# Will this change to a Trainium2 kernel pass its check?

The kernel runs 3 model parts in a row (lintf, moonenc, read2) on the 8 cores of one Trainium2 chip. It is written with Tile and Bass and kept as a source tree under src/, which a build step joins into one file. The check builds it, runs it in the instruction-level simulator with the race detector on, and compares the outputs with a reference. The source before the change passes.

## The change

~~~diff
--- a/src/lintf/program.py
+++ b/src/lintf/program.py
@@ -1,7 +1,6 @@
 from src.common import banks, exchange, warm
 from src.common.names import AF
-from src.lintf import late, merge, mix, mlp, norm1, project
-from src.lintf.config import LATE_WINDOWS
+from src.lintf import merge, mix, mlp, norm1, project
 from src.moonenc import program as moonenc
 from src.moonenc.project import tables
 from src.read2 import fill
@@ -77,9 +76,7 @@
     tables(K)
     moonenc.prepare(K)
     K.act.preload_act_table(AF.Gelu_apprx_tanh)
-    spin(4, 2)
-    fill.window(K, WINDOWS["h"])
-    fill.wait_all(K, K.pe, WINDOWS["h"].stop)
+    spin(4, 12)
     mlp.up(K, 0)
     mlp.up(K, 1)
     for i in (0, 1):
@@ -96,8 +93,7 @@
     K.act.preload_act_table(AF.Exp)
     mlp.bias(K)
     mlp.total(K, 0)
-    K.pe.wait_ge(K.lm.pa, 2)
-    late.window(K, LATE_WINDOWS[0])
+    fill.window(K, WINDOWS["part"])
     for p in (1, 2, 3):
         mlp.total(K, p)
 
--- a/src/moonenc/program.py
+++ b/src/moonenc/program.py
@@ -20,6 +20,7 @@
     K.pool.sem_inc(T.vec, 1)
     for e in (K.pe, K.act, K.dve):
         e.wait_ge(T.vec, 6)
+    fill.wait_all(K, K.pe, WINDOWS["part"].stop)
     for l in range(2):
         if l == 0:
             x, moved = lintf_mlp.result(K)
@@ -28,7 +29,8 @@
             normed.centered(K, mlp.result(K), T.dvA, T.poA, C.DV_A)
         project.scaled(K, l)
         if l == 0:
-            spin(4, 5)
+            late.window(K, LC.LATE_WINDOWS[0])
+            spin(4, 2)
         else:
             fill.turns(K, WINDOWS["norm1"])
             spin(2, 1)
@@ -41,16 +43,16 @@
         project.turn_by_position(K, l)
         if l == 0:
             late.window(K, LC.LATE_WINDOWS[1])
+            fill.window(K, WINDOWS["qkv0"])
             late.send(K, 0)
             late.wait_all(K, K.pe, LC.LATE_WINDOWS[1].stop)
+            fill.wait_all(K, K.pe, WINDOWS["qkv0"].stop)
         else:
             fill.free(K)
             fill.out(K, WINDOWS["norm1"], "dve")
             K.pe.wait_ge(T.acC, C.AC_C)
             fill.window(K, WINDOWS["qkv1"])
-            K.pe.wait_ge(T.acA, project.base_ac(l) + C.AC_A)
-            fill.window(K, WINDOWS["v1"])
-            fill.wait_all(K, K.pe, WINDOWS["v1"].stop)
+            fill.wait_all(K, K.pe, WINDOWS["qkv1"].stop)
         attend.run(K, l)
         if l == 0:
             late.window(K, LC.LATE_WINDOWS[2])
@@ -60,9 +62,11 @@
             late.wait_all(K, K.pe, 12)
         else:
             late.total(K, 1)
+            fill.window(K, WINDOWS["mix1"])
             mlp.merge(K, l, lambda: (fill.turns(K, WINDOWS["second1"]), spin(5, 3)))
             fill.out(K, WINDOWS["second1"], "act")
             fill.out(K, WINDOWS["second1"], "dve")
+            fill.wait_all(K, K.pe, WINDOWS["mix1"].stop)
         mlp.hidden(K, l)
         fill.wait_all(K, K.pe, WINDOWS["second1" if l else "mix0"].stop)
         mlp.second(K, l)
--- a/src/order.py
+++ b/src/order.py
@@ -5,11 +5,11 @@
 )
 OWN = ("l.xo", "m.cos", "m.sin")
 REST = (
-    ("lm", "land_mix", 16), ("lm", "out_mix", 16), "r.tab0",
-    ("lm", "land_h3", 16), ("lm", "out_h", 64), "m.wq0", "m.wk0", "m.wv0", "m.up00", "m.up01", "m.b_up0",
+    ("lm", "land_mix", 16), ("lm", "out_mix", 16), "m.up00", "m.up01", "m.b_up0",
+    ("lm", "land_h3", 16), ("lm", "out_h", 64), "r.tab0", "m.wq0", "m.wk0", "m.wv0",
     ("lm", "land_p3", 16), ("lm", "out_p", 64), "m.wo0", "r.tab1",
-    ("mm", "land_qkv0", 16), ("mm", "out_qkv0", 32), "m.dn00", "m.dn01", "r.tab2",
-    ("mm", "land_mix0", 16), ("mm", "out_mix0", 16), "m.wq1", "m.wk1", "m.wv1", "r.tab3",
+    ("mm", "land_qkv0", 16), ("mm", "out_qkv0", 32), "m.dn00", "m.dn01", "m.wq1", "m.wk1", "m.wv1",
+    ("mm", "land_mix0", 16), ("mm", "out_mix0", 16), "r.tab2", "r.tab3",
     ("mm", "peC", 4), "m.wo1", ("mm", "peC", 9), "m.up10", "m.up11", "m.b_up1",
     ("mm", "land_qkv1", 16), ("mm", "out_qkv1", 32), "m.dn10", "m.dn11", "r.g_m", "r.g_out", "r.tab4",
     ("mm", "land_mix1", 16), ("mm", "out_mix1", 16), "r.gate", "r.up", "r.wd", "r.tab5",
--- a/src/read2/config.py
+++ b/src/read2/config.py
@@ -2,17 +2,18 @@
 KB, KP = 6, 96
 GROUPS, TILES = 6, 8
 HALF = 288
-SLOT = (2, 1, 3, 0, 4, 5)
+SLOT = (1, 2, 3, 0, 4, 5)
 _WINDOWS = {
-    "h": ((5, "dve"), (6, "dve"), (7, "dve"), (4, "act")),
+    "part": ((5, "act"), (6, "dve"), (3, "act"), (6, "dve")),
+    "qkv0": ((1, "act"),),
     "mix0": ((2, "dve"),),
     "norm1": ((5, "dve"), (6, "dve")),
-    "qkv1": ((7, "act"), (0, "dve"), (1, "act")),
-    "v1": ((4, "dve"),),
+    "qkv1": ((7, "act"), (0, "dve"), (1, "act"), (7, "dve"), (0, "act")),
+    "mix1": ((4, "dve"),),
     "second1": ((7, "act"), (0, "dve")),
-    "h1": ((5, "act"), (7, "dve"), (6, "act"), (4, "dve"), (3, "act"), (2, "dve"), (5, "dve")),
-    "pt": ((6, "act"), (7, "dve"), (3, "act"), (2, "dve")),
-    "h2": ((6, "act"), (4, "dve"), (5, "act"), (7, "dve"), (3, "act"), (6, "dve")),
+    "h1": ((5, "act"), (7, "act"), (6, "act"), (4, "dve"), (5, "dve"), (7, "dve")),
+    "pt": ((6, "act"), (7, "dve"), (3, "act"), (7, "dve")),
+    "h2": ((6, "act"), (4, "dve"), (5, "act"), (7, "dve")),
 }
 _BLOCKS = [(g, b) for g in range(6) for b in range(4)]
 UNITS = _BLOCKS[:12] + [(0, 4), (1, 4), (2, 4)] + _BLOCKS[12:16] + [(3, 4)] + _BLOCKS[16:20] + [(4, 4)] + _BLOCKS[20:] + [(5, 4)]
~~~

## Review

The change moves fill windows, shuffles the order of loads and changes SLOT. How does fill.py place its units in banks, guard them with waits and count its increments?

~~~text
$ cat -n src/read2/fill.py | sed -n '1,46p'
1	from src.common import banks, gaps, mm
2	from src.common.names import AF, P
3	from src.common.stream import RING
4	from src.read2 import config as C
5	from src.order import N
6	def wait_all(K, engine, units):
7	    engine.wait_ge(K.rm.fd, gaps.count(C.FILL, units, "dve"))
8	    engine.wait_ge(K.rm.fa, gaps.count(C.FILL, units, "act"))
9	def free(K):
10	    K.pool.wait_ge(K.lm.out_b, 16 * 2)
11	    K.pool.sem_inc(K.mm.vec, 1)
12	    for e in (K.act, K.dve):
13	        e.wait_ge(K.mm.vec, 7)
14	def turns(K, units):
15	    pe, R = K.pe, K.r
16	    for u in units:
17	        g, b = C.UNITS[u]
18	        for w in gaps.before(C.FILL, u):
19	            by = C.FILL[w][1]
20	            pe.wait_ge(K.rm.fd if by == "dve" else K.rm.fa, gaps.count(C.FILL, w + 1, by))
21	        load = N[f"r.tab{g}"]
22	        pe.wait_ge(K.ring[load % RING], 16 * (load // RING + 1))
23	        out = banks.half(K.pairs, C.FILL[u][0])
24	        if b < 4:
25	            pairs = [(out[:, t * P : (t + 1) * P], R.tab[:, g * C.TILES + t, b * P : (b + 1) * P]) for t in range(C.TILES)]
26	        else:
27	            pairs = [(out[64 * (t // 4) : 64 * (t // 4) + 64, (t % 4) * P : (t % 4 + 1) * P], R.tab[:, g * C.TILES + t, 512:]) for t in range(C.TILES)]
28	        mm.turn(pe, K.c.ident, pairs).then_inc(K.rm.fp, 1)
29	def out(K, units, engine):
30	    R = K.r
31	    for u in units:
32	        if C.FILL[u][1] != engine:
33	            continue
34	        g, b = C.UNITS[u]
35	        src = banks.half(K.pairs, C.FILL[u][0])
36	        dst, src = (R.tabT[:, C.SLOT[g], b, :], src) if b < 4 else (R.tab4[:, g, :], src[:, :512])
37	        if engine == "dve":
38	            K.dve.wait_ge(K.rm.fp, u + 1)
39	            K.dve.tensor_copy(dst, src).then_inc(K.rm.fd, 1)
40	        else:
41	            K.act.wait_ge(K.rm.fp, u + 1)
42	            K.act.activation(dst, src, AF.Copy).then_inc(K.rm.fa, 1)
43	def window(K, units):
44	    turns(K, units)
45	    out(K, units, "act")
46	    out(K, units, "dve")
~~~

fill.turns reads the SBUF tables R.tab per group g, waits ring semaphores of load r.tab{g}, writes the banks.half view of a bank (1024 columns for b < 4, 512 for b = 4); fill.out copies into tabT at SLOT[g], or into tab4 for b = 4; fill.free gates act and dve on lm.out_b. What bytes do tabT, tab4 and tab occupy in read2/plan.py?

~~~text
$ cat -n src/read2/plan.py | sed -n '1,61p'
1	from src.common.arena import ZONES, Zone
2	from src.common.names import BF, F32, P
3	from src.read2.config import D, GROUPS, HID, KB, KP, OWN, TILES
4	class Plan:
5	    READOUT = ("stA", "pkA", "finA", "h2T", "pr", "pT", "o", "pack", "raw", "nm", "al", "gs", "stat", "cf", "cs", "small", "wide", "mixer", "fin")
6	    def __init__(self, nc, y):
7	        z = Zone(nc, "read", "r")
8	        self.gu = z.put("gu", [KP, KB, 2 * HID], BF)
9	        self.wd = z.put("wd", [KP, 2, D], BF)
10	        self.gain = z.put("gain", [OWN, 2, D], BF)
11	        self.h1A = z.put("h1A", [P, D], BF)
12	        self.ptA = z.put("ptA", [P, D], BF)
13	        self.h2A = z.put("h2A", [P, D], BF)
14	        self.rsA = z.put("rsA", [P, 2], F32)
15	        self.rmsA = z.put("rmsA", [P, 1], F32)
16	        self.stA = z.put("stA", [OWN, 8, 2], F32)
17	        self.tab = Zone(nc, "table", "r").put("tab", [P, GROUPS * TILES, D], BF)
18	        span = sum(ZONES[n][1] for n in ("mlp", "qkv", "x", "norm"))
19	        self.tabT = Zone(nc, "mlp", "r", span=span).put("tabT", [P, GROUPS, 4, 1024], BF)
20	        z = Zone(nc, "wo", "r")
21	        self.tab4 = z.put("tab4", [P, GROUPS, 512], BF)
22	        self.pkA = z.put("pkA", [P, D], BF)
23	        self.finA = z.put("finA", [P, D], BF)
24	        self.y = y[:OWN]
25	        z = Zone(nc, "turnw", "r")
26	        self.h1 = z.put("h1", [OWN, D], BF)
27	        self.hT = z.put("hT", [KP, KB, P], BF)
28	        self.th = z.put("th", [P, HID], F32)
29	        self.hid = z.put("hid", [P, HID], BF)
30	        self.hidT = z.put("hidT", [KP, 2, P], BF)
31	        self.part = z.put("part", [P, D], BF)
32	        self.h2 = z.put("h2", [OWN, D], BF)
33	        self.h2T = z.put("h2T", [P, 5, P], BF)
34	        self.pr = z.put("pr", [P, 2, 1024], BF)
35	        self.pT = z.put("pT", [P, 2, TILES, P], BF)
36	        self.o = z.put("o", [P, 2, D // 2], F32)
37	        self.pack = z.put("pack", [P, D], BF)
38	        self.st = z.put("st", [OWN, 2, 6], F32)
39	        self.mv = z.put("mv", [OWN, 2], F32)
40	        self.ms = z.put("ms", [OWN, 1], F32)
41	        self.rstd = z.put("rstd", [OWN, 1], F32)
42	        self.rs = z.put("rs", [OWN, 2], F32)
43	        self.raw = z.put("raw", [P, 8], F32)
44	        self.nm = z.put("nm", [P, 8], F32)
45	        self.al = z.put("al", [P, 8], F32)
46	        self.gs = z.put("gs", [P, 8], F32)
47	        self.stat = z.put("stat", [P, 2], F32)
48	        self.cf = z.put("cf", [OWN, 8], F32)
49	        self.cs = z.put("cs", [OWN, 8], F32)
50	        self.small = z.put("small", [OWN, 8], F32)
51	        self.wide = z.put("wide", [OWN, 8, OWN], BF)
52	        self.mixer = z.put("mixer", [P, OWN], BF)
53	        self.fin = z.put("fin", [OWN, D], BF)
54	NAMES = ("pe", "ac", "dv", "po", "fp", "fd", "fa", "sc", "mx", "ex", "tn", "ev", "va", "tot", "acc", "peC", "acC", "dvC", "sent")
55	LANDS = ("h1", "rs", "pt0", "pt1", "h2", "rms", "st", "pk0", "pk1", "fin", "y0", "y1")
56	class Marks:
57	    def __init__(self, tc):
58	        for n in NAMES:
59	            setattr(self, n, tc.alloc_semaphore("r_" + n))
60	        for n in LANDS:
61	            setattr(self, "land_" + n, tc.alloc_semaphore("r_land_" + n, fresh=True))
~~~

r.tabT is laid over the zones mlp, qkv, x and norm; r.tab4 lies at the start of zone wo. What tiles does lintf/plan.py place there, and at which offsets?

~~~text
$ cat -n src/lintf/plan.py | sed -n '1,53p'
1	from src.common.arena import Zone
2	from src.common.names import BF, F32, P
3	from src.lintf.config import NEXT
4	class Plan:
5	    def __init__(self, nc):
6	        def zone(name):
7	            return Zone(nc, name, "l")
8	        self.x = zone("x").put("x", [P, 6, 1024], BF)
9	        self.xh = zone("hid").put("xh", [P, 3, 1024], BF)
10	        z = zone("read")
11	        self.x2s = [z.put("x2" + n, [96, NEXT], BF) for n in ("hi", "lo")]
12	        self.hT = zone("norm").put("hT", [P, 8, 768], BF)
13	        z = zone("qkv")
14	        self.wq, self.wk, self.wv = (z.put(n, [P, 8, P], BF) for n in ("wq", "wk", "wv"))
15	        self.wo = zone("wo").put("wo", [P, 8, 1024], BF)
16	        z = zone("mlp")
17	        self.wd = z.put("wd", [P, 4, 1024], BF)
18	        self.wu = z.put("wu", [P, 8, 512], BF)
19	        self.h2A = zone("x").put("h2A", [P, 6144], BF)
20	        self.got = zone("norm").put("got", [P, 6, 1024], BF)
21	        self.hid = zone("hid").put("hid", [P, 4, 768], BF)
22	        self.part = zone("wo").put("part", [P, 6, 1024], BF)
23	        z = zone("keep")
24	        self.qT = z.put("qT", [P, 768], BF)
25	        self.kT = z.put("kT", [P, 768], BF)
26	        self.e = z.put("e", [P, 2, 384], F32)
27	        self.xh2 = z.put("xh2", [96, 1024], BF, at=3072)
28	        z.at = 6144
29	        self.ktok = z.put("ktok", [P, 5, P], BF)
30	        self.va = z.put("va", [P, 6, 2, 65], BF)
31	        self.A = z.put("A", [P, 2, 6, P], BF)
32	        self.state = z.put("state", [P, 5, 130], BF)
33	        self.mix = z.put("mix", [P, 6, P], BF)
34	        self.mixT = z.put("mixT", [P, 8, 6, 16], BF)
35	        self.mixA = z.put("mixA", [P, 8, 96], BF)
36	        self.xo = z.put("xo", [97, 1024], BF)
37	        self.h2 = z.put("h2", [P, 6, 8, 16], BF)
38	        z.at = 21696
39	        self.x2 = z.put("x2", [96, 1024], F32)
40	        self.y = z.put("y", [96, 1024], BF)
41	        self.st = z.put("st", [P, 2, 2, 6], F32)
42	        self.mv = z.put("mv", [P, 6, 2], F32)
43	        self.rstd = z.put("rstd", [P, 6], F32)
44	        self.nmr = z.put("nmr", [P, 3], F32)
45	        self.den = z.put("den", [P, 6, 2], F32)
46	NAMES = ("two", "pe1", "ac1", "dv1", "po1", "pe2", "ac2", "dv2", "pe3", "ac3", "dv3", "po3", "up", "hid", "dn", "pd", "pa", "sm", "bp", "bd", "ba", "bs", "y", "ready", "out_ready", "out_mix", "out_h", "out_p", "out_b")
47	LANDS = ("mix", "h0", "h1", "h2", "h3", "p0", "p1", "p2", "p3", "b0", "b1")
48	class Marks:
49	    def __init__(self, tc):
50	        for n in NAMES:
51	            setattr(self, n, tc.alloc_semaphore("l_" + n, fresh=n == "ready"))
52	        for n in LANDS:
53	            setattr(self, "land_" + n, tc.alloc_semaphore("l_land_" + n, fresh=True))
~~~

The two plans show r.tabT laid over the zones mlp, qkv, x and norm, where lintf puts wd, wu, the q, k, v weights, x, h2A, hT and got; r.tab4 lies at the start of zone wo, where lintf puts wo and part. Which offsets and sizes do the zones have?

~~~text
$ cat -n src/common/arena.py | sed -n '1,24p'
1	ZONES = {}
2	BASE = 16512
3	def _lay(sizes):
4	    at = BASE
5	    for name, size in sizes:
6	        ZONES[name] = (at, size)
7	        at += size
8	_lay([("const", 6656), ("turnw", 37440), ("table", 55296), ("read", 13120),
9	      ("wo", 16384), ("mlp", 16384), ("qkv", 8192), ("x", 12288), ("norm", 12288), ("hid", 6144), ("keep", 28256)])
10	END = max(a + n for a, n in ZONES.values())
11	class Zone:
12	    def __init__(self, nc, zone, layer, span=None):
13	        self.nc, self.layer, (self.start, self.size) = nc, layer, ZONES[zone]
14	        self.size = span or self.size
15	        self.at = 0
16	    def put(self, name, shape, dtype, at=None):
17	        at = self.at if at is None else at
18	        n = 1
19	        for d in shape[1:]:
20	            n *= d
21	        n *= 4 if "32" in str(dtype) else 2
22	        assert at % 32 == 0 and at + n <= self.size, (name, at, n, self.size)
23	        self.at = at + (n + 31) // 32 * 32
24	        return self.nc.alloc_sbuf_tensor_at(f"{self.layer}_{name}", list(shape), dtype, offset=self.start + at)
~~~

Zone mlp is 16384 bytes and tabT spans 49152, so a slot is 8192 bytes: slot 0 is wd, slot 1 wu, slot 2 zone qkv, slot 3 the head of x. The change sends table 0 into wu. What stands ahead of and behind each window on the engines in moonenc/program.py?

~~~text
$ cat -n src/moonenc/program.py | sed -n '1,68p'
1	from src.common import banks, warm
2	from src.lintf import config as LC
3	from src.lintf import late
4	from src.lintf import mlp as lintf_mlp
5	from src.moonenc import attend, mlp, normed, project
6	from src.moonenc import config as C
7	from src.read2 import fill
8	from src.read2.config import WINDOWS
9	def prepare(K):
10	    K.pool.memset(K.m.hM[96:, 3, :], 1.0).then_inc(K.mm.vec, 1)
11	    for n, t in enumerate((K.m.qT, K.m.kT)):
12	        K.pool.wait_ge(K.mm.vec, 3 + n)
13	        K.pool.memset(t[:], 0.0).then_inc(K.mm.vec, 1)
14	def run(K):
15	    M, T = K.m, K.mm
16	    def spin(bank, count):
17	        warm.spin(K.pe, K.c.ident, banks.bank(K.pairs, bank), count)
18	    for n, sends in (("ready", 1), ("mix", 1), ("h", 4)):
19	        K.pool.wait_ge(getattr(K.lm, "out_" + n), 16 * sends)
20	    K.pool.sem_inc(T.vec, 1)
21	    for e in (K.pe, K.act, K.dve):
22	        e.wait_ge(T.vec, 6)
23	    for l in range(2):
24	        if l == 0:
25	            x, moved = lintf_mlp.result(K)
26	            normed.centered(K, [(x, (K.lm.sm, 1))], T.dvA, T.poA, 0, moved)
27	        else:
28	            normed.centered(K, mlp.result(K), T.dvA, T.poA, C.DV_A)
29	        project.scaled(K, l)
30	        if l == 0:
31	            spin(4, 5)
32	        else:
33	            fill.turns(K, WINDOWS["norm1"])
34	            spin(2, 1)
35	        ready = [(T.dvA, 3)] if l == 0 else [(T.dvA, C.DV_A + 4), (T.acA, C.AC_A + 1)]
36	        normed.turned(K, M.hT, C.GAIN + 2 * l, 0, T.peA, T.acA, l * C.PE_A, *ready)
37	        if l:
38	            mlp.kept(K)
39	        spin(2 if l else 4, 2)
40	        project.sums(K, l)
41	        project.turn_by_position(K, l)
42	        if l == 0:
43	            late.window(K, LC.LATE_WINDOWS[1])
44	            late.send(K, 0)
45	            late.wait_all(K, K.pe, LC.LATE_WINDOWS[1].stop)
46	        else:
47	            fill.free(K)
48	            fill.out(K, WINDOWS["norm1"], "dve")
49	            K.pe.wait_ge(T.acC, C.AC_C)
50	            fill.window(K, WINDOWS["qkv1"])
51	            K.pe.wait_ge(T.acA, project.base_ac(l) + C.AC_A)
52	            fill.window(K, WINDOWS["v1"])
53	            fill.wait_all(K, K.pe, WINDOWS["v1"].stop)
54	        attend.run(K, l)
55	        if l == 0:
56	            late.window(K, LC.LATE_WINDOWS[2])
57	            fill.window(K, WINDOWS["mix0"])
58	            mlp.merge(K, l, lambda: (late.window(K, LC.LATE_WINDOWS[3]), spin(0, 5), fill.wait_all(K, K.pe, WINDOWS["mix0"].stop)))
59	            late.send(K, 1)
60	            late.wait_all(K, K.pe, 12)
61	        else:
62	            late.total(K, 1)
63	            mlp.merge(K, l, lambda: (fill.turns(K, WINDOWS["second1"]), spin(5, 3)))
64	            fill.out(K, WINDOWS["second1"], "act")
65	            fill.out(K, WINDOWS["second1"], "dve")
66	        mlp.hidden(K, l)
67	        fill.wait_all(K, K.pe, WINDOWS["second1" if l else "mix0"].stop)
68	        mlp.second(K, l)
~~~

The old order has fill.window(h) before mlp.up, and qkv1, v1, second1 in moonenc. Units shift: part is units 0 to 3, qkv0 unit 4, qkv1 units 8 to 12, mix1 unit 13. What does lintf/program.py run after line 80, with late windows and waits?

~~~text
$ cat -n src/lintf/program.py | sed -n '78,102p'
78	    moonenc.prepare(K)
79	    K.act.preload_act_table(AF.Gelu_apprx_tanh)
80	    spin(4, 2)
81	    fill.window(K, WINDOWS["h"])
82	    fill.wait_all(K, K.pe, WINDOWS["h"].stop)
83	    mlp.up(K, 0)
84	    mlp.up(K, 1)
85	    for i in (0, 1):
86	        mlp.down(K, i)
87	    mlp.send(K, 0)
88	    mlp.up(K, 2)
89	    mlp.up(K, 3)
90	    for i in (2, 3):
91	        mlp.down(K, i)
92	    mlp.send(K, 1)
93	    for i in (4, 5):
94	        mlp.down(K, i)
95	        mlp.send(K, i - 2)
96	    K.act.preload_act_table(AF.Exp)
97	    mlp.bias(K)
98	    mlp.total(K, 0)
99	    K.pe.wait_ge(K.lm.pa, 2)
100	    late.window(K, LATE_WINDOWS[0])
101	    for p in (1, 2, 3):
102	        mlp.total(K, p)
~~~

The programs show that mlp.up, mlp.total and mlp.bias surround the new part window. Which banks, semaphores and tiles do those functions of lintf/mlp.py use, and in what engine order?

~~~text
$ cat -n src/lintf/mlp.py | sed -n '1,78p'
1	from src.common import banks, exchange, mm
2	from src.common.names import AF, OP, P
3	from src.common.stream import RING
4	from src.lintf import config as C
5	from src.order import N
6	DOWN = (7, 0, 1)
7	def up(K, p):
8	    pe, act, L, M, c = K.pe, K.act, K.l, K.lm, K.c.cols
9	    i, n = C.PIECES[p]
10	    if p == 0:
11	        for load in (N["l.wu0"], N["l.wu1"]):
12	            pe.wait_ge(K.ring[load % RING], 16 * (load // RING + 1))
13	    pe.wait_ge(getattr(M, f"land_h{p}"), 16)
14	    rows = L.h2A[:, 1024 * i : 1024 * (i + n)].rearrange("p (s i j r) -> p j i s r", s=8, i=n, j=8)
15	    for g in (2 * p, 2 * p + 1):
16	        if g >= 3:
17	            pe.wait_ge(M.hid, 2 * (g - 3) + 2)
18	        acc = banks.bank(K.pairs, 4 + g % 3)
19	        for k in range(2):
20	            m = 2 * (g % 2) + k
21	            out = acc[:, k * n * P : (k + 1) * n * P].rearrange("p (i s r) -> p i s r", i=n, r=16)
22	            last = mm.chain(pe, out, [(L.wu[:, j, :].rearrange("p (c m) -> p m c", m=4)[:, m, :], rows[:, j]) for j in range(8)])
23	        last.then_inc(M.up, 1)
24	        act.wait_ge(K.vec, 5)
25	        act.wait_ge(M.up, g + 1)
26	        for k in range(2):
27	            m = 2 * (g % 2) + k
28	            src = acc[:, k * n * P : (k + 1) * n * P]
29	            act.activation(L.hid[:, m, i * P : (i + n) * P], src, AF.Gelu_apprx_tanh, bias=c[:, C.B_UP + m : C.B_UP + m + 1]).then_inc(M.hid, 1)
30	def down(K, i):
31	    pe, act, dve, L, M = K.pe, K.act, K.dve, K.l, K.lm
32	    if i == 0:
33	        pe.wait_ge(K.ring[N["l.wd"] % RING], 16 * (N["l.wd"] // RING + 1))
34	    pe.wait_ge(M.hid, 4 * sum(first <= i for first, _ in C.PIECES))
35	    if i in (1, 2):
36	        pe.wait_ge(M.ac3, 4 + i)
37	    if i >= 3:
38	        pe.wait_ge(M.pd if i % 2 else M.pa, (i - 3) // 2 + 1)
39	    acc = banks.bank(K.pairs, DOWN[i % 3])[:, : C.NEXT]
40	    mm.chain(pe, acc, [(L.hid[:, m, i * P : (i + 1) * P], L.wd[:, m, : C.NEXT]) for m in range(4)]).then_inc(M.dn, 1)
41	    if i % 2 == 0:
42	        dve.wait_ge(M.dn, i + 1)
43	        dve.tensor_copy(L.part[:, i, : C.NEXT], acc).then_inc(M.pd, 1)
44	    else:
45	        act.wait_ge(M.dn, i + 1)
46	        act.activation(L.part[:, i, : C.NEXT], acc, AF.Copy).then_inc(M.pa, 1)
47	def send(K, p):
48	    pool, L, M = K.pool, K.l, K.lm
49	    i, n = C.SENDS[p]
50	    pool.wait_ge(M.pd, (i + n + 1) // 2)
51	    pool.wait_ge(M.pa, (i + n) // 2)
52	    dst, src = L.got[:, i : i + n, : C.NEXT], L.part[:, i : i + n, : C.NEXT]
53	    exchange.scatter(pool, dst, src, getattr(M, f"land_p{p}"), M.out_p, "R (S r) i c -> S (R r) i c", r=16)
54	def bias(K):
55	    pe, M, c = K.pe, K.lm, K.c
56	    pe.wait_ge(K.ring[N["l.b_mdown"] % RING], 16 * (N["l.b_mdown"] // RING + 1))
57	    pe.wait_ge(M.dv3, 10)
58	    pe.wait_ge(M.ac3, 4)
59	    row = slice(C.ROW_D, C.ROW_D + 1)
60	    pe.wait_ge(M.two, 2)
61	    pairs = [(c.ones[row, :96], c.rows[row, : C.NEXT])] + [(c.ident[:96, :96], x[:]) for x in K.l.x2s]
62	    mm.chain(pe, banks.bank(K.pairs, 2)[:96, : C.NEXT], pairs, stop=False)
63	def total(K, p):
64	    pe, L, M = K.pe, K.l, K.lm
65	    i0, n = C.SENDS[p]
66	    pe.wait_ge(getattr(M, f"land_p{p}"), 16)
67	    last = p == len(C.SENDS) - 1
68	    pairs = [(K.c.pick[:, 80 - 16 * i : 176 - 16 * i], L.got[:, i, : C.NEXT]) for i in range(i0, i0 + n)]
69	    m = mm.chain(pe, banks.bank(K.pairs, 2)[:96, : C.NEXT], pairs, start=False, stop=last)
70	    if last:
71	        m.then_inc(M.sm, 1)
72	def result(K):
73	    act, L, M = K.act, K.l, K.lm
74	    acc = banks.bank(K.pairs, 2)[:96, : C.NEXT]
75	    def moved(semaphore, count):
76	        act.wait_ge(semaphore, count)
77	        act.activation(L.y[:, : C.NEXT], acc, AF.Copy).then_inc(M.y, 1)
78	    return acc, moved
~~~

The sum of bank 2 in mlp.total stays open over p 0 to 3, down uses banks 7, 0 and 1, up banks 4 to 6. Pool waits for pd and pa in lintf mlp.send before the vec increment to 6 that PE awaits. Which banks, semaphores and waits does moonenc/project.py use around the moved late window zero and the new qkv0 window?

~~~text
$ cat -n src/moonenc/project.py | sed -n '1,63p'
1	from src.common import banks, exchange
2	from src.common.names import AF, OP
3	from src.common.stream import RING
4	from src.moonenc import config as C
5	from src.moonenc import normed
6	from src.order import N
7	def tables(K):
8	    pool, c, M = K.pool, K.c, K.mm
9	    for n in ("cos", "sin"):
10	        pool.wait_ge(K.ring[N["m." + n] % RING], 16 * (N["m." + n] // RING + 1))
11	    pool.tensor_scalar(c.turn[:, 0], c.turn_raw[:], C.SCALE, None, OP.mult).then_inc(M.vec, 1)
12	    pool.tensor_copy(c.turn[:, 1], c.turn_raw[:]).then_inc(M.vec, 1)
13	def base_ac(l):
14	    return l * (C.AC_A + 1)
15	def scaled(K, l):
16	    pool, M, po, base = K.pool, K.m, K.mm.poA, l * C.PO_A
17	    pool.wait_ge(po, base + 1)
18	    pool.wait_ge(K.mm.vec, 2)
19	    pool.tensor_scalar(M.turn[:], K.c.turn[:], M.rstd[:], None, OP.mult).then_inc(po, 1)
20	    pool.tensor_scalar(M.rq[:], M.rstd[:], C.SCALE, None, OP.mult).then_inc(po, 1)
21	def sums(K, l):
22	    pe, M, T = K.pe, K.m, K.mm
23	    for n, name in enumerate("qkv"):
24	        load = N[f"m.w{name}{l}"]
25	        pe.wait_ge(K.ring[load % RING], 16 * (load // RING + 1))
26	        out = banks.bank(K.pairs, 2 + n)[: C.OWN, : C.D]
27	        if l and name == "v":
28	            pe.wait_ge(T.acC, C.AC_C)
29	        for b in normed.ORDER:
30	            if n == 0:
31	                normed.wait_block(K, b, (T.dvA, l * C.DV_A + 5), (T.acA, base_ac(l)))
32	            last = pe.matmul(out, M.hT[:, b, :], M.w[name][:, b, :], start=b == 0, stop=b == 3)
33	        last.then_inc(T.peA, 1)
34	def turn_by_position(K, l):
35	    act, dve, pool, M, T = K.act, K.dve, K.pool, K.m, K.mm
36	    pe0, ac0, dv0 = l * C.PE_A, base_ac(l), l * C.DV_A
37	    qk = K.pairs[1][: C.OWN, :, : C.D].rearrange("p t (h e) -> p t h e", e=C.E)
38	    for e in (act, dve):
39	        e.wait_ge(T.poA, (l + 1) * C.PO_A)
40	    for n, factor in enumerate((M.rq, M.rstd)):
41	        act.wait_ge(T.peA, pe0 + 3 + n)
42	        act.activation(M.qkv[:, :, n, 32:], qk[:, n, :, 32:], AF.Copy, scale=factor[:]).then_inc(T.acA, 1)
43	    v = banks.bank(K.pairs, 4)[: C.OWN, : C.D].rearrange("p (h e) -> p h e", e=C.E)
44	    act.wait_ge(T.peA, pe0 + 5)
45	    act.activation(M.qkv[:, :, 2, :], v, AF.Copy, scale=M.rstd[:]).then_inc(T.acA, 1)
46	    out = getattr(T, f"out_qkv{l}")
47	    pool.wait_ge(T.acA, ac0 + 5)
48	    exchange.scatter(pool, M.qkvA[:, :, 104:], M.qkv[:, :, 2, :], T.land_v[l], out, "R (i r) S c -> S (R r) i c", r=16)
49	    src = qk[:, :, :, :32].rearrange("p t h (m two) -> p two t h m", two=2)
50	    dst = M.qkv[:, :, 0:2, :32].rearrange("p h t (m two) -> p two t h m", two=2)
51	    for t in range(2):
52	        cos, sin = (M.turn[:, t, n, :].unsqueeze(1).to_broadcast([C.OWN, 8, 16]) for n in range(2))
53	        dve.wait_ge(T.acA, ac0 + 3 + t)
54	        for n, (part, table) in enumerate(((0, cos), (1, sin), (1, cos), (0, sin))):
55	            product = dve.tensor_tensor(M.tmp[:, n, t], src[:, part, t], table, OP.mult)
56	            if t:
57	                product.then_inc(T.dvA, 1)
58	    for n, op in enumerate((OP.subtract, OP.add)):
59	        dve.wait_ge(T.dvA, dv0 + 9 + 2 * n)
60	        dve.tensor_tensor(dst[:, n], M.tmp[:, 2 * n], M.tmp[:, 2 * n + 1], op).then_inc(T.dvA, 1)
61	    pool.wait_ge(T.dvA, dv0 + 13)
62	    src = M.qkv[:, :, 0:2, :].rearrange("p h t e -> p h (t e)")
63	    exchange.scatter(pool, M.qkvA[:, :, :104], src, T.land_qkv[l], out, "R (i r) S c -> S (R r) i c", r=16)
~~~

The same lines leave the other users of banks and windows unlisted. Which lines in src/read2 call fill, WINDOWS, SLOT, tabT, tab4 or the fd, fa, fp counters, so that readers with counts of their own show up?

~~~text
$ grep -rnE 'fill\.|WINDOWS\[|SLOT|tabT|tab4|rm\.f[dap]|\.f[dap]\b|C\.FILL|UNITS' src/read2
src/read2/config.py:5:SLOT = (2, 1, 3, 0, 4, 5)
src/read2/config.py:18:UNITS = _BLOCKS[:12] + [(0, 4), (1, 4), (2, 4)] + _BLOCKS[12:16] + [(3, 4)] + _BLOCKS[16:20] + [(4, 4)] + _BLOCKS[20:] + [(5, 4)]
src/read2/config.py:23:    WINDOWS[_name] = range(_at, _at + len(_units))
src/read2/readout.py:25:            mm.chain(pe, out[n], [(R.h2T[:, b, :], R.tabT[:, C.SLOT[g], b, n * 512 : (n + 1) * 512])], start=b == 0, stop=False)
src/read2/readout.py:28:        last = mm.chain(pe, out[n], [(R.h2T[half, 4, :], R.tab4[half, g, :])], start=False)
src/read2/plan.py:19:        self.tabT = Zone(nc, "mlp", "r", span=span).put("tabT", [P, GROUPS, 4, 1024], BF)
src/read2/plan.py:21:        self.tab4 = z.put("tab4", [P, GROUPS, 512], BF)
src/read2/fill.py:7:    engine.wait_ge(K.rm.fd, gaps.count(C.FILL, units, "dve"))
src/read2/fill.py:8:    engine.wait_ge(K.rm.fa, gaps.count(C.FILL, units, "act"))
src/read2/fill.py:17:        g, b = C.UNITS[u]
src/read2/fill.py:18:        for w in gaps.before(C.FILL, u):
src/read2/fill.py:19:            by = C.FILL[w][1]
src/read2/fill.py:20:            pe.wait_ge(K.rm.fd if by == "dve" else K.rm.fa, gaps.count(C.FILL, w + 1, by))
src/read2/fill.py:23:        out = banks.half(K.pairs, C.FILL[u][0])
src/read2/fill.py:28:        mm.turn(pe, K.c.ident, pairs).then_inc(K.rm.fp, 1)
src/read2/fill.py:32:        if C.FILL[u][1] != engine:
src/read2/fill.py:34:        g, b = C.UNITS[u]
src/read2/fill.py:35:        src = banks.half(K.pairs, C.FILL[u][0])
src/read2/fill.py:36:        dst, src = (R.tabT[:, C.SLOT[g], b, :], src) if b < 4 else (R.tab4[:, g, :], src[:, :512])
src/read2/fill.py:38:            K.dve.wait_ge(K.rm.fp, u + 1)
src/read2/fill.py:39:            K.dve.tensor_copy(dst, src).then_inc(K.rm.fd, 1)
src/read2/fill.py:41:            K.act.wait_ge(K.rm.fp, u + 1)
src/read2/fill.py:42:            K.act.activation(dst, src, AF.Copy).then_inc(K.rm.fa, 1)
src/read2/program.py:6:    fill.window(K, WINDOWS["h1"])
src/read2/program.py:10:    fill.window(K, WINDOWS["pt"])
src/read2/program.py:13:    fill.window(K, WINDOWS["h2"])
~~~

Open is bank 3 in part. Which banks, semaphores and waits do the lines of lintf/merge.py show, and is the last reader of bank 3 awaited by PE before line 99 of the lintf program?

~~~text
$ grep -rnE 'def |bank|half\(|pairs|pe\.|wait_ge|then_inc' src/lintf/merge.py
1:from src.common import banks, exchange, mm, norm, vectors
8:def residual(K):
10:    pe.wait_ge(K.lm.ac2, mix.AC["states"][1])
12:        pe.wait_ge(K.ring[N["l." + n] % RING], 16 * (N["l." + n] // RING + 1))
14:        mm.chain(pe, banks.bank(K.pairs, n)[:96, :], [(K.c.ident1[:], L.xo[:, 512 * n : 512 * n + 512])], stop=False)
15:def columns(K):
17:    pe.wait_ge(K.lm.ac2, mix.AC["turned"][1])
19:        pe.wait_ge(K.ring[N[n] % RING], 16 * (N[n] // RING + 1))
20:    up, gains = banks.half(K.pairs, 4)[:, :8], banks.half(K.pairs, 7)[: MC.KP, :16]
22:    vectors.turn(pe, c, gains, MC.VEC, 4, MC.D, MC.KB).then_inc(K.vec, 1)
23:    act.wait_ge(K.vec, 3)
24:    vectors.out(act, c.cols[:, C.B_UP : C.B_UP + 4], up, 1, 4).then_inc(K.vec, 1)
25:    vectors.out(act, c.cols[: MC.KP, MC.GAIN : MC.GAIN + 16], gains, 4, MC.KB).then_inc(K.vec, 1)
26:def sums(K):
28:    pe.wait_ge(K.vec, 5)
29:    pe.wait_ge(M.land_mix, 16)
31:        pe.wait_ge(K.ring[N["l." + n] % RING], 16 * (N["l." + n] // RING + 1))
34:        mm.chain(pe, banks.bank(K.pairs, n)[:96, :], [(L.mixA[:, r, :], L.wo[:, r, at]) for r in range(8)], start=False).then_inc(M.pe3, 1)
35:def normed(K):
37:    half = [banks.bank(K.pairs, n)[:96, :] for n in range(2)]
40:        dve.wait_ge(M.pe3, 1 + n)
42:    last.then_inc(M.dv3, 1)
43:    dve.wait_ge(M.dv3, 1)
44:    dve.bn_aggr(mv, st).then_inc(M.dv3, 1)
45:    dve.wait_ge(M.dv3, 2)
46:    dve.tensor_scalar(mv[:, 1:2], mv[:, 1:2], C.EPS, None, OP.add).then_inc(M.dv3, 1)
47:    pool.wait_ge(M.dv3, 3)
48:    norm.inverse(pool, rstd, mv[:, 1:2], K.c.half[:96]).then_inc(M.po3, 1)
49:    dve.wait_ge(M.po3, 1)
50:    norm.minus(dve, nmr, mv[:, 0:1], rstd).then_inc(M.dv3, 1)
51:    norm.center(dve, L.xh2[:, :512], half[0], mv[:, 0:1], rstd).then_inc(M.dv3, 1)
52:    act.wait_ge(M.dv3, 4)
53:    norm.center_act(act, L.xh2[:, 512:], half[1], nmr, rstd).then_inc(M.ac3, 1)
54:def turned(K):
56:    pe.wait_ge(M.dv3, 5)
57:    pe.wait_ge(M.ac3, 1)
60:        out = banks.half(K.pairs, 2 + n)
61:        mm.turn(pe, K.c.ident, [(out[:, (j % 5) * 96 : (j % 5 + 1) * 96], x[:, j, :]) for j in blocks]).then_inc(M.pe3, 1)
62:    dve.wait_ge(M.pe3, 3)
63:    act.wait_ge(M.pe3, 4)
(53 lines in all)
~~~

No fill.wait_all stands in read2, and readout.py lines 25 and 28 read tabT and tab4 on PE without a fill wait of their own. Which waits on act and dve stand ahead of those matmuls, and which banks does readout take after window h2?

~~~text
$ cat -n src/read2/readout.py | sed -n '1,65p'
1	from src.common import banks, exchange, mm, softmax
2	from src.common.names import AF, OP, P
3	from src.read2 import config as C
4	def rows(K):
5	    pe, act, dve, R, T = K.pe, K.act, K.dve, K.r, K.rm
6	    pe.wait_ge(T.land_h2, 16)
7	    a, b = (banks.half(K.pairs, n) for n in (2, 3))
8	    x = R.h2A
9	    mm.turn(pe, K.c.ident, [(a[:, n * P : (n + 1) * P], x[:, n * P : (n + 1) * P]) for n in range(2)]).then_inc(T.pe, 1)
10	    last = [(b[64 * n : 64 * n + 64, 256:384], x[:, 512:]) for n in range(2)]
11	    mm.turn(pe, K.c.ident, [(b[:, n * P : (n + 1) * P], x[:, (n + 2) * P : (n + 3) * P]) for n in range(2)] + last).then_inc(T.pe, 1)
12	    dve.wait_ge(T.pe, 9)
13	    dve.tensor_copy(R.h2T[:, 0:2, :].rearrange("p b t -> p (b t)"), a[:, :256]).then_inc(T.dv, 1)
14	    act.wait_ge(T.pe, 10)
15	    act.activation(R.h2T[:, 2:5, :].rearrange("p b t -> p (b t)"), b[:, :384], AF.Copy).then_inc(T.ac, 1)
16	def scores(K, g):
17	    pe, R, T = K.pe, K.r, K.rm
18	    if g >= 2:
19	        pe.wait_ge(T.ex, 1 if g == 2 else 2 * (g - 2))
20	    out = [K.pairs[g % 2][:, n, :] for n in range(2)]
21	    for n in range(2):
22	        for b in range(4):
23	            if g == n == 0 and b % 2 == 0:
24	                pe.wait_ge(T.dv if b == 0 else T.ac, 17 if b == 0 else 4)
25	            mm.chain(pe, out[n], [(R.h2T[:, b, :], R.tabT[:, C.SLOT[g], b, n * 512 : (n + 1) * 512])], start=b == 0, stop=False)
26	    for n in range(2):
27	        half = slice(64 * n, 64 * n + 64)
28	        last = mm.chain(pe, out[n], [(R.h2T[half, 4, :], R.tab4[half, g, :])], start=False)
29	    last.then_inc(T.sc, 1)
30	def running_max(K, g):
31	    dve, R, T = K.dve, K.r, K.rm
32	    raw, new = R.raw[:, g : g + 1], R.nm[:, g : g + 1]
33	    dve.wait_ge(T.sc, g + 1)
34	    softmax.minus_max(dve, raw, K.pairs[g % 2][:]).then_inc(T.mx, 1)
35	    dve.wait_ge(T.mx, 2 * g + 1)
36	    if g == 0:
37	        dve.wait_ge(T.land_rms, 16)
38	        dve.tensor_scalar(new, raw, R.rmsA[:], None, OP.mult).then_inc(T.mx, 1)
39	    else:
40	        dve.scalar_tensor_tensor(new, raw, R.rmsA[:], R.nm[:, g - 1 : g], OP.mult, OP.min).then_inc(T.mx, 1)
41	def weights(K, g):
42	    act, R, T = K.act, K.r, K.rm
43	    if g == 0:
44	        act.wait_ge(T.land_rms, 16)
45	    act.wait_ge(T.mx, 2 * g + 2)
46	    if g >= 2:
47	        act.wait_ge(T.tn, g - 1)
48	    pr = R.pr[:, g % 2, :].rearrange("p (n k) -> p n k", n=2)
49	    softmax.exps(act, pr, K.pairs[g % 2][:], R.nm[:, g : g + 1], R.gs[:, g : g + 1], R.rmsA[:]).then_inc(T.ex, 1)
50	    if g:
51	        act.activation(R.al[:, g : g + 1], R.nm[:, g - 1 : g], AF.Exp, scale=-1.0, bias=R.nm[:, g : g + 1]).then_inc(T.ex, 1)
52	def turned(K, g):
53	    pe, act, R, T = K.pe, K.act, K.r, K.rm
54	    pe.wait_ge(T.ex, 1 if g == 0 else 2 * g)
55	    if g >= 2:
56	        pe.wait_ge(T.ev, g - 1)
57	    out = banks.half(K.pairs, 4 + g % 2)
58	    mm.turn(pe, K.c.ident, [(out[:, v * P : (v + 1) * P], R.pr[:, g % 2, v * P : (v + 1) * P]) for v in range(C.TILES)]).then_inc(T.tn, 1)
59	    act.wait_ge(T.tn, g + 1)
60	    if g >= 2:
61	        act.wait_ge(T.va, g - 1)
62	    act.activation(R.pT[:, g % 2].rearrange("p v t -> p (v t)"), out, AF.Copy).then_inc(T.ev, 1)
63	def sums(K, g):
64	    dve, R, T = K.dve, K.r, K.rm
65	    total = R.stat[:, 1:2]
~~~

Bank 3 of the part window follows merge.turned, which turns into banks 2 and 3, and whose readers lie after line 63. Do their increments lie within dv3 10 and ac3 4 to 6, which PE awaits in bias and down?

~~~text
$ cat -n src/lintf/merge.py | sed -n '54,89p'
54	def turned(K):
55	    pe, act, dve, L, M, c = K.pe, K.act, K.dve, K.l, K.lm, K.c.cols
56	    pe.wait_ge(M.dv3, 5)
57	    pe.wait_ge(M.ac3, 1)
58	    x = L.xh2[:].rearrange("p (c j) -> p j c", j=8)
59	    for n, blocks in enumerate((range(5), range(5, 8))):
60	        out = banks.half(K.pairs, 2 + n)
61	        mm.turn(pe, K.c.ident, [(out[:, (j % 5) * 96 : (j % 5 + 1) * 96], x[:, j, :]) for j in blocks]).then_inc(M.pe3, 1)
62	    dve.wait_ge(M.pe3, 3)
63	    act.wait_ge(M.pe3, 4)
64	    for j in range(8):
65	        src = banks.half(K.pairs, 2 + j // 5)[:, (j % 5) * 96 : (j % 5 + 1) * 96].rearrange("p (i r) -> p i r", r=16)
66	        gain, bias = c[:, C.G_M[j] : C.G_M[j] + 1], c[:, C.B_M[j] : C.B_M[j] + 1]
67	        if j < 5:
68	            dve.tensor_scalar(L.h2[:, :, j, :], src, gain, bias, OP.mult, OP.add).then_inc(M.dv3, 1)
69	        else:
70	            act.activation(L.h2[:, :, j, :], src, AF.Identity, scale=gain, bias=bias).then_inc(M.ac3, 1)
71	    act.wait_ge(M.dv3, 5)
72	    for n in range(2):
73	        act.activation(L.x2[:, 512 * n : 512 * n + 512], banks.bank(K.pairs, n)[:96, :], AF.Copy).then_inc(M.ac3, 1)
74	def in_two(K):
75	    pool, L, M = K.pool, K.l, K.lm
76	    hi, lo = L.x2s
77	    x = L.x2[:, : C.NEXT]
78	    pool.wait_ge(M.ac3, 6)
79	    pool.tensor_copy(hi[:], x).then_inc(M.two, 1)
80	    pool.wait_ge(M.two, 1)
81	    pool.tensor_tensor(lo[:], x, hi[:], OP.subtract).then_inc(M.two, 1)
82	def spread(K):
83	    pool, L, M = K.pool, K.l, K.lm
84	    pool.wait_ge(M.dv3, 10)
85	    pool.wait_ge(M.ac3, 4)
86	    for p, (i, n) in enumerate(C.PIECES):
87	        dst = L.h2A[:, 1024 * i : 1024 * (i + n)].rearrange("p (s f) -> p s f", s=8)
88	        src = L.h2[:, i : i + n].rearrange("p i j r -> p (i j r)")
89	        exchange.gather(pool, dst, src, getattr(M, f"land_h{p}"), M.out_h, "R p f -> S p R f")
~~~

The merge lines close the part window: act reads of bank 3 count within ac3 4, and down waits for ac3 6. Open is what orders bank 3 before readout.rows, since main.py was not read. Does the changed kernel pass the check?

## Verdict

1. The change moves fill units and late window 0, swaps slots 1 and 2, and reorders loads.
2. Memory: slot 1 is wu, last read by mlp.up on PE before part; a copy waits for fp, which PE raises later. Slot 0 (wd) is written from unit 15 on. Unit 12 writes tab4 over l.part after fill.free.
3. Banks: down waits for all gelu outputs (banks 4, 5, 6) and ac3 6 (bank 3). Late window 0 lost pa 2, but PE waits for vec 6, raised by Pool after mlp.send waited for pd and pa; part is waited for too. qkv0 takes bank 1 after sums waited for acA. The fa wait of qkv1 follows the act copy of bank 4. mix1 takes bank 4 after attend and is awaited before hidden.
4. Loads: wq1, wk1 and wv1 now follow out_qkv0 32, whose sends need peA 5, after the last read of the old weights. Each table is queued before its window needs it, so no cycle was found.
5. Heaviest risk, open: unit 24 (act, bank 3) before readout.rows; no wait for it was read. Old unit 28 needed the same order and passed, so a computed wait in a file not read, such as main.py, is likely. Weighed together: passes.

Forecast: passes.

## The check

~~~text
tile_stack_lintf_moonenc_read2.py: 41 modules, 1892 lines
Relative error of output 0 in the simulator: 3.094e-03
Relative error of output 1 in the simulator: 3.559e-03
Relative error of output 2 in the simulator: 9.280e-03
1 passed
~~~

## What the pass rests on

The check passed, so bank 3 before readout.rows is ordered by something unread. The strongest candidate for a break is the new wait for part on PE. Do main.py, schedule.py or any other file of src/ hold further waits on the fill counters or calls of fill outside the programs?

~~~text
$ grep -rnE 'fill\.(wait_all|window|free|turns|out)|rm\.f[dap]|T\.f[dap]' src
src/schedule.py:66:        fill.wait_all(K, K.pool, len(FILL))
src/moonenc/program.py:23:    fill.wait_all(K, K.pe, WINDOWS["part"].stop)
src/moonenc/program.py:35:            fill.turns(K, WINDOWS["norm1"])
src/moonenc/program.py:46:            fill.window(K, WINDOWS["qkv0"])
src/moonenc/program.py:49:            fill.wait_all(K, K.pe, WINDOWS["qkv0"].stop)
src/moonenc/program.py:51:            fill.free(K)
src/moonenc/program.py:52:            fill.out(K, WINDOWS["norm1"], "dve")
src/moonenc/program.py:54:            fill.window(K, WINDOWS["qkv1"])
src/moonenc/program.py:55:            fill.wait_all(K, K.pe, WINDOWS["qkv1"].stop)
src/moonenc/program.py:59:            fill.window(K, WINDOWS["mix0"])
src/moonenc/program.py:60:            mlp.merge(K, l, lambda: (late.window(K, LC.LATE_WINDOWS[3]), spin(0, 5), fill.wait_all(K, K.pe, WINDOWS["mix0"].stop)))
src/moonenc/program.py:65:            fill.window(K, WINDOWS["mix1"])
src/moonenc/program.py:66:            mlp.merge(K, l, lambda: (fill.turns(K, WINDOWS["second1"]), spin(5, 3)))
src/moonenc/program.py:67:            fill.out(K, WINDOWS["second1"], "act")
src/moonenc/program.py:68:            fill.out(K, WINDOWS["second1"], "dve")
src/moonenc/program.py:69:            fill.wait_all(K, K.pe, WINDOWS["mix1"].stop)
src/moonenc/program.py:71:        fill.wait_all(K, K.pe, WINDOWS["second1" if l else "mix0"].stop)
src/read2/fill.py:7:    engine.wait_ge(K.rm.fd, gaps.count(C.FILL, units, "dve"))
src/read2/fill.py:8:    engine.wait_ge(K.rm.fa, gaps.count(C.FILL, units, "act"))
src/read2/fill.py:20:            pe.wait_ge(K.rm.fd if by == "dve" else K.rm.fa, gaps.count(C.FILL, w + 1, by))
src/read2/fill.py:28:        mm.turn(pe, K.c.ident, pairs).then_inc(K.rm.fp, 1)
src/read2/fill.py:38:            K.dve.wait_ge(K.rm.fp, u + 1)
src/read2/fill.py:39:            K.dve.tensor_copy(dst, src).then_inc(K.rm.fd, 1)
src/read2/fill.py:41:            K.act.wait_ge(K.rm.fp, u + 1)
src/read2/fill.py:42:            K.act.activation(dst, src, AF.Copy).then_inc(K.rm.fa, 1)
src/read2/program.py:6:    fill.window(K, WINDOWS["h1"])
src/read2/program.py:10:    fill.window(K, WINDOWS["pt"])
src/read2/program.py:13:    fill.window(K, WINDOWS["h2"])
src/lintf/program.py:96:    fill.window(K, WINDOWS["part"])
~~~

One more wait was shown: schedule.py line 66 makes Pool wait for the whole fill list. How do the lines around it order the blocks, and does anything there let PE wait before readout, or restrain PE between part and late window 0?

~~~text
$ cat -n src/schedule.py | sed -n '20,80p'
20	def setup(tc, ins):
21	    nc = tc.nc
22	    K = SimpleNamespace(tc=tc, nc=nc, pe=nc.tensor, act=nc.scalar, dve=nc.vector, pool=nc.gpsimd, sp=nc.sync)
23	    K.pairs, K.ring, K.c = banks.place(nc), stream.ring(tc), Consts(nc)
24	    K.made, K.vec, K.end, K.end2, K.gone, K.gone2 = (tc.alloc_semaphore(n) for n in ("made", "vec", "end", "end2", "gone", "gone2"))
25	    K.l, K.lm = LintfPlan(nc), LintfMarks(tc)
26	    K.m, K.mm = MoonencPlan(nc, K.l.y), MoonencMarks(tc)
27	    K.r, K.rm = Read2Plan(nc, K.m.y), Read2Marks(tc)
28	    K.ins = {n: {k[len(n) + 1 :]: v for k, v in ins.items() if k.startswith(n + "_")} for n in ("lintf", "moonenc", "read2")}
29	    return K
30	def weights(K):
31	    loads = lintf_loads.loads(K.l, K.c, K.ins["lintf"]) | moonenc_loads.loads(K.m, K.c, K.ins["moonenc"]) | read2_loads.loads(K.r, K.ins["read2"])
32	    stream.run(K.act, K, order.EARLY, order.N, loads)
33	    stream.run(K.sp, K, order.FIRST, order.N, loads)
34	    pid = K.sp.partition_id()
35	    loads |= lintf_loads.own(K.l, K.ins["lintf"], pid) | moonenc_loads.own(K.c, K.ins["moonenc"], pid)
36	    stream.run(K.sp, K, order.OWN + order.REST, order.N, loads)
37	def spread_results(K, y0, y1):
38	    K.pool.wait_ge(K.rm.land_h2, 16)
39	    exchange.gather(K.pool, y0[:, :, :], K.l.y[:], K.rm.land_y0, K.rm.sent, "R p f -> S R p f")
40	    exchange.gather(K.pool, y1[:, :, :], K.m.y[:], K.rm.land_y1, K.rm.sent, "R p f -> S R p f")
41	    K.sp.wait_ge(K.rm.land_y0, 16)
42	    K.sp.wait_ge(K.rm.land_y1, 16)
43	    K.sp.sem_inc(K.gone, 1)
44	def placed(K):
45	    own = [getattr(K.r, n) for n in K.r.READOUT]
46	    found = []
47	    for plan in (K.c, K.l, K.m, K.r):
48	        for v in vars(plan).values():
49	            found += v if isinstance(v, list) else list(v.values()) if isinstance(v, dict) else [v]
50	    found = [t for t in found if hasattr(t, "alloc_name") and all(t is not o for o in own)]
51	    both = [K.c.ident, K.r.h2A, K.r.rmsA, K.r.tab, K.r.tabT, K.r.tab4, *K.pairs]
52	    results = [K.l.y, K.m.y]
53	    layers = [t[:] for t in found + K.pairs if all(t is not y for y in results)]
54	    return layers, [t[:] for t in results], [t[:] for t in own + both if t is not K.r.finA]
55	def run(tc, ins, outs):
56	    K = setup(tc, ins)
57	    nc = tc.nc
58	    y = [nc.dram_tensor(f"y{n}_all", [8, 96, width], BF) for n, width in ((0, 1024), (1, 416))]
59	    layers, results, readout_only = placed(K)
60	    with tc.tile_critical(name="layers", done={(K.end, 1): layers, (K.gone, 1): [t[:, :, :] for t in y] + results}):
61	        K.act.preload_act_table(AF.Exp)
62	        weights(K)
63	        lintf.run(K)
64	        moonenc.run(K)
65	        read2.enter(K)
66	        fill.wait_all(K, K.pool, len(FILL))
67	        K.pool.sem_inc(K.end, 1)
68	        spread_results(K, *y)
69	    for n in range(2):
70	        nc.sync.dma_start(outs[n].rearrange("(i s r) c -> s i r c", s=8, r=16), y[n][:, :, :].rearrange("s (i r) c -> s i r c", r=16))
71	    tc.no_sync_barrier()
72	    with tc.tile_critical(name="readout", done={(K.end2, 1): readout_only, (K.gone2, 1): [K.r.finA[:]]}):
73	        read2.leave(K)
74	        K.sp.wait_ge(K.rm.land_fin, 16)
75	        K.sp.sem_inc(K.gone2, 1)
76	        for n, sends in (("qkv0", 2), ("qkv1", 2), ("mix0", 1), ("mix1", 1)):
77	            K.pool.wait_ge(getattr(K.mm, "out_" + n), 16 * sends)
78	        K.pool.wait_ge(K.rm.sent, 16 * 12)
79	        K.pool.sem_inc(K.end2, 1)
80	    nc.sync.dma_start(outs[2][:, :], K.r.finA[:])
~~~

schedule.py lines 66 to 72 showed Pool waiting for the whole fill list before it signals the end of the layers block, which precedes readout; that is likely what orders bank 3. Between part and late window 0, PE has just line 23 on the fill counters. Does the kernel fail without that line?

Line 23 of src/moonenc/program.py makes PE wait until act and DVE have copied units 0 to 3 out of banks 5, 6 and 3. Late window 0 then writes banks 5, 7 and 6, and its gaps.before looks just at the LATE list, so it has no wait for fill copies. The vec count of 6 comes from Pool, which does not wait for fd or fa there. Without the line, the matmuls of late unit 0 in bank 5 are unordered with the act copy of fill unit 0, and those of late unit 2 in bank 6 with the DVE copy of fill unit 3.

~~~diff
--- a/src/moonenc/program.py
+++ b/src/moonenc/program.py
@@ -20,7 +20,6 @@
     K.pool.sem_inc(T.vec, 1)
     for e in (K.pe, K.act, K.dve):
         e.wait_ge(T.vec, 6)
-    fill.wait_all(K, K.pe, WINDOWS["part"].stop)
     for l in range(2):
         if l == 0:
             x, moved = lintf_mlp.result(K)
~~~

The build should succeed, and the run should stop with a PsumBankConflict between a PE matmul of late window 0 and the act copy of a part unit in bank 5.

~~~text
tile_stack_lintf_moonenc_read2.py: 41 modules, 1891 lines
E   concourse.bass_interp.WorkerRaceCondition: Worker process crashed during simulation: 2 (exit code 1), 5 (exit code 1), 6 (exit code 1)
E   Worker 2 raised bass_rust.PsumBankConflict: PSUM bank conflict (core 1): PE WRITE(pair2) and the earlier Activation READ(pair2) both use PSUM bank 5, partitions 0-31, and nothing orders them: the earlier instruction is Activation instruction #72 and engine PE is only synchronized with Activation instructions through #71. Two engines may not access one 2048-byte PSUM bank within the same 32-partition quadrant at the same time, reads included and whether or not their bytes overlap (here partitions 0-127 on Activation and 0-127 on PE): the bank is one single-ported RAM per partition and the hardware does not arbitrate. On trn2 the NEFF runs to completion and NRT reports TRAINIUM_NC_ERROR_TYPE_PSUM_COLLISION (NRT_EXEC_COMPLETED_WITH_ERR, code 1004), a colliding read can return corrupted data and a colliding Activation or DVE write is mostly dropped; measured for every pairing of a PE write, an Activation read or write and a DVE read or write in one block, clean across quadrants and across banks. Order the two with a semaphore wait, or put them on different banks. (neuron-cc's schedul
E   Prior Instruction I-1260 : ACT Activation wait:S[r_fp]>=1 out=[dt.bfloat16@timed_kernel/r_tabT_184_set+4096:[[24576, 128], [1, 1024]]] in=[dt.bfloat16@pair2_set+1024:[[2048, 128], [1, 1024]], 0, 1, 0] func=ActivationFunctionType.Copy  update:S[r_fa]++1 layer=timed_kernel
E   Current Instruction I-1298 :  PE Matmult wait:S[m_vec]>=6 out=[dt.float32@pair2_set+512:[[1024, 128], [1, 304]]] in=[dt.bfloat16@timed_kernel/l_wd_114_set+416:[[4096, 128], [1, 304]], dt.bfloat16@timed_kernel/l_hid_118_set:[[3072, 128], [1, 128]]] start_tensor_calc=True stop_tensor_calc=False tile_size=(128, 128) tile_position=(0, 0)  layer=timed_kernel
E   Prior READ AP: PhysicalAccessPattern(ap=[[2048, 128], [1, 1024]], offset=1024, dtype=dt.bfloat16, dynamic_ap_info=None, memref='pair2', memsetref='pair2_set', shape_register=None, bass_ap=None)
E   Current WRITE AP: PhysicalAccessPattern(ap=[[1024, 128], [1, 304]], offset=512, dtype=dt.float32, dynamic_ap_info=None, memref='pair2', memsetref='pair2_set', shape_register=None, bass_ap=None)
E   Prior Instruction Traceback:
E     File "test_sim_stack_lintf_moonenc_read2.py", line 1161, in test_tile_stack_lintf_moonenc_read2
E       _rtest()
E     File "test_sim_stack_lintf_moonenc_read2.py", line 867, in test_tile_stack_lintf_moonenc_read2
E       _ret = tile_stack_lintf_moonenc_read2_kernel(tc, ins, outs)
E     File "src/main.py:12, in tile_stack_lintf_moonenc_read2_kernel
E       schedule__run(tc, ins, outs)
E     File "src/schedule.py:63, in schedule__run
E       lintf_program__run(K)
E     File "src/lintf/program.py:96, in lintf_program__run
E       read2_fill__window(K, read2_config__WINDOWS["part"])
E     File "src/read2/fill.py:45, in read2_fill__window
E       read2_fill__out(K, units, "act")
E     File "src/read2/fill.py:42, in read2_fill__out
E       K.act.activation(dst, src, common_names__AF.Copy).then_inc(K.rm.fa, 1)
E   Current Instruction Traceback:
E     File "test_sim_stack_lintf_moonenc_read2.py", line 1161, in test_tile_stack_lintf_moonenc_read2
E       _rtest()
E     File "test_sim_stack_lintf_moonenc_read2.py", line 867, in test_tile_stack_lintf_moonenc_read2
E       _ret = tile_stack_lintf_moonenc_read2_kernel(tc, ins, outs)
E     File "src/main.py:12, in tile_stack_lintf_moonenc_read2_kernel
E       schedule__run(tc, ins, outs)
E     File "src/schedule.py:64, in schedule__run
E       moonenc_program__run(K)
E     File "src/moonenc/program.py:31, in moonenc_program__run
E       lintf_late__window(K, lintf_config__LATE_WINDOWS[0])
E     File "src/lintf/late.py:14, in lintf_late__window
E       common_mm__chain(pe, acc, [(L.hid[:, m, i * common_names__P : (i + 1) * common_names__P], L.wd[:, m, at]) for m in range(4)]).then_inc(M.bp, 1)
E     File "src/common/mm.py:4, in common_mm__chain
E       last = pe.matmul(out, lhsT, rhs, start=start and n == 0, stop=stop and n == len(pairs) - 1, skip_group_check=True)
E   (The other workers' errors are in this exception's `raised`, and on stderr.)
1 failed
~~~

## Why

In the changed src/moonenc/program.py, line 23 makes PE wait on r_fd and r_fa until the copies of window part have left banks 5, 6 and 3; late window 0 comes after that line. The check passed with it. With only that line removed, the run failed with PsumBankConflict on bank 5: nothing ordered unit 0's act copy, which waits for r_fp 1, before a PE matmul of late window 0, which waited for m_vec 6. The runs do not isolate banks 6 and 3, the moved loads or the new SLOT.

PE's wait for the copies of the first fill window stood ahead of the next matmuls in that window's banks, in the source before (window h, then mlp.up) and in the version that passed (part, then late window 0); without it the latter failed.

Read before the verdict: src/read2/fill.py:1-46, src/read2/plan.py:1-61, src/lintf/plan.py:1-53, src/common/arena.py:1-24, src/moonenc/program.py:1-68, src/lintf/program.py:78-102, src/lintf/mlp.py:1-78, src/moonenc/project.py:1-63, src/read2/readout.py:1-65, src/lintf/merge.py:54-89.
